# Will this change to a Trainium2 kernel pass its check?

The kernel runs 3 model parts in a row (granite350, mixerl, yuan) on the 8 cores of one Trainium2 chip. It is written with Tile and Bass and kept as a source tree under src/, which a build step joins into one file. The check builds it, runs it in the instruction-level simulator with the race detector on, and compares the outputs with a reference. The source before the change passes.

## The change

~~~diff
--- a/src/granite350/mlp.py
+++ b/src/granite350/mlp.py
@@ -103,7 +103,7 @@
 def output(S, nc, k, e):
     m, own = k.g, rows(e, True)
     k.y0_ready = []
-    for n, (line, eng) in enumerate(((S.dve, nc.vector), (S.pool, nc.gpsimd))):
+    for n, (line, eng) in enumerate((((S.dve, nc.vector), (S.pool, nc.gpsimd))[e], (S.pool, nc.gpsimd))):
         half = slice(512 * n, 512 * n + 512)
         k.y0_ready.append((line, line.settle(eng.tensor_tensor(m.y0[own, half], m.got[own, half], m.x1[own, half], op=ALU.add))))
         S.leave(line, m.y0, m.got, m.x1)
--- a/src/mixerl/channels.py
+++ b/src/mixerl/channels.py
@@ -51,12 +51,12 @@
 def first(S, nc, k):
     m, c, ar = k.m, k.consts, k.arena
     k.hT_ready = {}
-    scaled = yuan_fold.scale(S, nc, k, range(4, 8))
     for j in C.FIRST:
         came, power = factor(S, nc, k, j)
         S.pe.wait(S.dve, came)
         warm.keep(S, nc, k, 5, 10)
         turn(S, nc, k, j, norm(S, nc, k, j, power))
+    scaled = yuan_fold.scale(S, nc, k, range(4, 8))
     normed = norm(S, nc, k, 2, factor(S, nc, k, 2)[1])
     S.dve.wait(S.act, scaled)
     yuan_fold.add(S, nc, k, range(4, 8))
--- a/src/mixerl/order.py
+++ b/src/mixerl/order.py
@@ -16,14 +16,13 @@
         mlp.late_up(S, nc, k)
         S.pool.mark(nc.gpsimd.tensor_copy(k.consts.ident32[:], k.consts.ident[:]))
         S.leave(S.pool, k.consts.ident, k.consts.ident32)
-    k.stream.batch("y_in011", sent=(m.hn, g.y0))
+    k.stream.batch("y_in010", sent=(m.hn, g.y0))
     with section("mixer_tokens") as S:
         tokens.run(S, nc, k)
     for out, src in zip(m.x2full, m.x2b):
         ex.gather_rows(out, src)
     with section("granite_late_down") as S:
         mlp.late_down(S, nc, k)
-    ex.pair((g.got[mlp.rows(mlp.LATE, True), :], g.part[mlp.rows(mlp.LATE, False), :]))
     warm.waiting(k, 5, 20)
     k.stream.batch("y_in111", sent=m.x2b)
     with section("mixer_channels") as S:
@@ -32,11 +31,11 @@
         ex.scatter(m.got[j], m.part[j])
     with section("mixer_last") as S:
         channels.last(S, nc, k)
-        mlp.output(S, nc, k, mlp.LATE)
         yuan_fold.add(S, nc, k, (2, 3))
     with section("mixer_output") as S:
         output.first(S, nc, k)
     ex.send(m.y1[0][:], m.y1o[0][:], repeat="R p t f -> S p t R f")
+    ex.pair((g.got[mlp.rows(mlp.LATE, True), :], g.part[mlp.rows(mlp.LATE, False), :]))
     k.stream.batch("y_down1", sent=m.y1o[0:1])
     with section("yuan_fold") as S:
         yuan_fold.run(S, nc, k, range(8, 11))
--- a/src/setup.py
+++ b/src/setup.py
@@ -34,9 +34,8 @@
     granite_plan.loads_down(k.stream, k.w)
     yuan_plan.loads_in(k.stream, yw, ((0, 0, 0), (0, 0, 1)))
     mixer_plan.loads(k.stream, mw, "m_tok")
-    yuan_plan.loads_in(k.stream, yw, ((0, 1, 0),))
     mixer_plan.loads(k.stream, mw, "m_down")
-    yuan_plan.loads_in(k.stream, yw, ((0, 1, 1), *((1, g, h) for g in range(2) for h in range(2))))
+    yuan_plan.loads_in(k.stream, yw, ((0, 1, 0), (0, 1, 1), *((1, g, h) for g in range(2) for h in range(2))))
     yuan_plan.loads_down(k.stream, yw)
     k.beats = Beats(tc)
     k.sems = {n: tc.alloc_semaphore(f"in_{n}") for n in ("x", "cos", "sin", "gains", "late", "last", "rows", *k.rows)}
--- a/src/yuan/order.py
+++ b/src/yuan/order.py
@@ -1,3 +1,4 @@
+from src.granite350 import mlp
 from src.mixerl import channels
 from src.mixerl import output as mixer_output
 from src.yuan import config as C
@@ -9,6 +10,8 @@
         hidden.run(S, nc, k)
         for h in range(2):
             hidden.down(S, nc, k, 0, h, first=True)
+    with section("granite_late_output") as S:
+        mlp.output(S, nc, k, mlp.LATE)
     ex.gather(y.y0[:], k.g.y0[:])
     part(k, 0)
     part(k, 1)
~~~

## Review

The change moves the LATE exchange pair, mlp.output, one scale call and the loading order of the weights. This first read asks what src/mixerl/order.py holds around these moves: which sections, batches and exchanges stand there?

~~~text
$ cat -n src/mixerl/order.py | sed -n '1,60p'
1	from src.common import warm
2	from src.granite350 import mlp
3	from src.granite350.config import EARLY
4	from src.mixerl import channels, hand, output, tokens
5	from src.mixerl import config as C
6	from src.yuan import fold as yuan_fold
7	def run(k):
8	    nc, g, m, ex, section = k.nc, k.g, k.m, k.ex, k.beats.section
9	    own = dict(rearrange="R (j i) (S f) -> S (i R) j f", sizes={"i": 16})
10	    with section("mixer_hand") as S:
11	        mlp.output(S, nc, k, mlp.EARLY)
12	        hand.run(S, nc, k)
13	    ex.send(m.ht[:], m.hn[0:EARLY, :], **own)
14	    ex.send(m.xt[:], g.y0[0:EARLY, :], **own)
15	    with section("granite_late_up") as S:
16	        mlp.late_up(S, nc, k)
17	        S.pool.mark(nc.gpsimd.tensor_copy(k.consts.ident32[:], k.consts.ident[:]))
18	        S.leave(S.pool, k.consts.ident, k.consts.ident32)
19	    k.stream.batch("y_in011", sent=(m.hn, g.y0))
20	    with section("mixer_tokens") as S:
21	        tokens.run(S, nc, k)
22	    for out, src in zip(m.x2full, m.x2b):
23	        ex.gather_rows(out, src)
24	    with section("granite_late_down") as S:
25	        mlp.late_down(S, nc, k)
26	    ex.pair((g.got[mlp.rows(mlp.LATE, True), :], g.part[mlp.rows(mlp.LATE, False), :]))
27	    warm.waiting(k, 5, 20)
28	    k.stream.batch("y_in111", sent=m.x2b)
29	    with section("mixer_channels") as S:
30	        channels.first(S, nc, k)
31	    for j in C.FIRST:
32	        ex.scatter(m.got[j], m.part[j])
33	    with section("mixer_last") as S:
34	        channels.last(S, nc, k)
35	        mlp.output(S, nc, k, mlp.LATE)
36	        yuan_fold.add(S, nc, k, (2, 3))
37	    with section("mixer_output") as S:
38	        output.first(S, nc, k)
39	    ex.send(m.y1[0][:], m.y1o[0][:], repeat="R p t f -> S p t R f")
40	    k.stream.batch("y_down1", sent=m.y1o[0:1])
41	    with section("yuan_fold") as S:
42	        yuan_fold.run(S, nc, k, range(8, 11))
43	        yuan_fold.on_pe(S, nc, k, range(11, 16))
~~~

Order.py shows the pair at line 26 and mlp.output LATE at line 35, ahead of yuan_fold.add for 2 and 3 and of the exchange send at line 39. This read asks what mlp.py does and what memory it touches.

~~~text
$ cat -n src/granite350/mlp.py | sed -n '1,80p'
1	from src.common import transpose
2	from src.common.matmul import accumulate
3	from src.common.types import ACT, ALU, BF
4	from src.granite350 import config as C
5	EARLY, LATE = 0, 1
6	BANKS = dict(w_gate=(0, 1), w_up=(2, 3), flip=(4, 5), down=(6, 7))
7	def rows(e, own):
8	    a = 64 * (e if own else 1 - e)
9	    return slice(a, a + 64)
10	def factors(S, nc, k):
11	    small, fr = k.g.small, k.g.fr
12	    S.dve.settle(nc.vector.tensor_copy(small[:, 8:10], k.r2.broadcast_to((128, 2))))
13	    for e in (EARLY, LATE):
14	        last = nc.vector.tensor_copy(small[rows(e, False), 8 + e : 9 + e], fr[rows(e, False), :])
15	    k.factors_ready = S.dve.mark(last)
16	    S.leave(S.dve, fr, small)
17	def factor(k, e):
18	    return k.g.small[:, 8 + e : 9 + e]
19	def products(S, nc, k, e, name, ready=()):
20	    x, marks = k.g.xT[e], []
21	    for h in range(2):
22	        w = k.stream.tiles[f"{name}{h}"]
23	        if ready:
24	            S.pe.wait(S.dve, ready[h])
25	        for n in range(2):
26	            pairs = [(x[:, 4 * h + i, :], w[:, i, 512 * n : 512 * n + 512]) for i in range(4)]
27	            marks.append(accumulate(S, nc, k.arena.bank(BANKS[name][n]), pairs, first=h == 0, last=h == 1))
28	    S.leave(S.pe, x, *[k.stream.tiles[f"{name}{h}"] for h in range(2)], k.arena.pairs[BANKS[name][0] // 2])
29	    return marks[2:]
30	def gate(S, nc, k, e, marks):
31	    done = []
32	    for n in range(2):
33	        S.act.wait(S.pe, marks[n])
34	        done.append(S.act.mark(nc.scalar.activation(k.g.sg[n][:], k.arena.bank(BANKS["w_gate"][n]), ACT.Silu, scale=factor(k, e))))
35	    S.leave(S.act, k.g.small, *k.g.sg, k.arena.pairs[BANKS["w_gate"][0] // 2])
36	    return done
37	def up(S, nc, k, e, marks, gated):
38	    done = []
39	    for n in range(2):
40	        S.dve.wait(S.pe, marks[n])
41	        S.dve.wait(S.act, gated[n])
42	        bank = k.arena.bank(BANKS["w_up"][n])
43	        done.append(S.dve.mark(nc.vector.scalar_tensor_tensor(k.g.hid[n][:], bank, factor(k, e), k.g.sg[n][:], op0=ALU.mult, op1=ALU.mult)))
44	    return done
45	def flip(S, nc, k, e, n, ready, line, copy):
46	    m = k.g
47	    out = k.arena.bank(BANKS["flip"][n]).bitcast(BF)
48	    S.pe.wait(S.dve, ready)
49	    units = m.hid[n][:].rearrange("p (c i) -> p i c", i=4)
50	    t = transpose.blocks(S, nc, k.consts.ident, [out[:, 128 * i : 128 * i + 128] for i in range(4)], [units[:, i, :] for i in range(4)])
51	    line.wait(S.pe, t)
52	    return line, line.mark(copy(m.hidT[:, 2 * e + n].rearrange("p k t -> p (k t)"), out[:, 0:512]))
53	def down(S, nc, k, e, n, ready=((), ())):
54	    for f in range(2):
55	        w = k.stream.tiles[f"w_down{f}"]
56	        if ready[f]:
57	            S.pe.wait(*ready[f])
58	        pairs = [(k.g.hidT[:, 2 * e + f, i, :], w[:, i, 512 * n : 512 * n + 512]) for i in range(4)]
59	        mark = accumulate(S, nc, k.arena.bank(BANKS["down"][n]), pairs, first=f == 0, last=f == 1)
60	    return mark
61	def evacuate(S, nc, k, e, n, mark):
62	    m, half, bank = k.g, slice(512 * n, 512 * n + 512), k.arena.bank(BANKS["down"][n])
63	    own, other = rows(e, True), rows(e, False)
64	    S.act.wait(S.pe, mark)
65	    S.act.mark(nc.scalar.activation(m.part[other, half], bank[other, :], ACT.Copy, scale=C.RESIDUAL))
66	    S.dve.wait(S.pe, mark)
67	    S.dve.mark(nc.vector.scalar_tensor_tensor(m.x1[own, half], bank[own, :], C.RESIDUAL, m.x1[own, half], op0=ALU.mult, op1=ALU.add))
68	def early(S, nc, k, came, turned):
69	    m, ar = k.g, k.arena
70	    ready = [S.dve.mark(nc.vector.tensor_copy(m.xT[0][:, 4 * h : 4 * h + 4, 64:128], m.xr[0][:, 4 * h : 4 * h + 4, :])) for h in range(2)]
71	    came()
72	    factors(S, nc, k)
73	    S.act.mark(nc.scalar.copy(m.xT[1][:, :, 0:64], m.xr[1][:]))
74	    S.leave(S.act, m.xT[1], m.xr[1])
75	    marks = products(S, nc, k, EARLY, "w_gate", ready)
76	    S.act.wait(S.dve, k.factors_ready)
77	    gated = gate(S, nc, k, EARLY, marks)
78	    hid = up(S, nc, k, EARLY, products(S, nc, k, EARLY, "w_up"), gated)
79	    ready = [flip(S, nc, k, EARLY, n, hid[n], line, copy) for n, (line, copy) in enumerate(((S.act, nc.scalar.copy), (S.dve, nc.vector.tensor_copy)))]
80	    turned()
~~~

The lines of mlp.py up to 80 place the residual sums in m.x1 on DVE. This read asks where the granite tensors got, part, y0 and x1 lie and which of them share a region.

~~~text
$ cat -n src/granite350/plan.py | sed -n '1,80p'
1	from types import SimpleNamespace
2	from src.common.arena import RECV
3	from src.common.types import BF, F32
4	ORDER = "(h p k) -> p h k"
5	def tensors(ar):
6	    def at(cell, name, shape, dtype=BF, at=0):
7	        return ar.cell(cell, "g_" + name, shape, dtype, at)
8	    return SimpleNamespace(
9	        x=at("x", "x", [128, 1024]),
10	        y0=at("y0", "y0", [128, 1024]),
11	        hT=at("hT", "hT", [128, 8, 128]),
12	        rope_a=at("rope_a", "rope_a", [128, 1024], F32),
13	        rope_b=at("rope_b", "rope_b", [128, 1024], F32),
14	        kr=at("kr", "kr", [128, 256]),
15	        v=at("v", "v", [128, 256]),
16	        qr=at("qr", "qr", [128, 1024]),
17	        vx=at("vx", "vx", [128, 8, 4, 65]),
18	        kT=at("kT", "kT", [128, 4, 8, 128]),
19	        kTp=ar.place("g_kTp", [128, 4, 6, 128], BF, RECV + 36928),
20	        qT=at("qT", "qT", [128, 4, 8, 4, 16]),
21	        p=[at("p", f"p{i}", [128, 512], at=1024 * i) for i in range(4)],
22	        mixT=at("mixT", "mixT", [128, 2, 4, 128]),
23	        mixN=at("mixN", "mixN", [128, 2, 4, 2, 64]),
24	        small=at("small", "small", [128, 64], F32),
25	        mrow=at("small", "mrow", [128, 16], at=256),
26	        junk0=at("mixT", "junk0", [128, 1024]),
27	        x1=at("rope_a", "x1", [128, 1024], F32),
28	        hidT=at("rope_b", "hidT", [128, 4, 4, 128]),
29	        x1b=at("qr", "x1b", [128, 1024]),
30	        xs=[at(cell, f"xs{e}", [128, 8, 64]) for e, cell in enumerate(("xo", "part"))],
31	        xr=[ar.place(f"g_xr{e}", [128, 8, 64], BF, RECV + 28736 + 1024 * e) for e in range(2)],
32	        xT=[at("hT", "xT0", [128, 8, 128]), at("qT", "xT1", [128, 8, 128], at=2048)],
33	        got=ar.place("g_got", [128, 1024], BF, RECV),
34	        fr=ar.place("g_fr", [128, 1], F32, RECV + 30784),
35	        fo=at("small2", "fo", [128, 1], F32, 448),
36	        sg=[at("p", f"sg{i}", [128, 512], F32, 2048 * i) for i in range(2)],
37	        hid=[at("mixN", f"hid{i}", [128, 512], at=1024 * i) for i in range(2)],
38	        junk=at("qT", "junk", [128, 1024]),
39	        part=at("xs", "part", [128, 1024]),
40	        kall=ar.place("g_kall", [128, 8, 256], BF, RECV),
41	        vall=ar.place("g_vall", [128, 8, 256], BF, RECV + 4096),
42	    )
43	def tile(x, t):
44	    return x.rearrange("p (h c k) -> p h k c", h=2, k=4)[:, t // 4, t % 4, :]
45	def loads(stream, w):
46	    def rows(name, h, cols=slice(0, 1024)):
47	        return w[name].rearrange("(h p k) n -> p h k n", h=2, k=4)[:, h, :, cols]
48	    def narrow(name):
49	        part = (w[name].rearrange("(h p k) n -> p h (k n)", h=2, k=4), lambda t: t[:].rearrange("p (h k) n -> p h (k n)", h=2))
50	        stream.add(name, [128, 8, 256], [part])
51	    def queries(n):
52	        parts = [(rows("w_q", h, slice(512 * n, 512 * n + 512)), lambda t, h=h: t[:, 4 * h : 4 * h + 4, :]) for h in range(2)]
53	        stream.add(f"w_q{n}", [128, 8, 512], parts)
54	    narrow("w_k")
55	    queries(0)
56	    narrow("w_v")
57	    queries(1)
58	    wo = w["w_o"].rearrange("(kp kv g e) n -> kp kv e g n", kp=2, kv=2, g=4)
59	    for kp in range(2):
60	        stream.add(f"w_o{kp}", [128, 4, 1024], [(wo[kp, kv], lambda t, kv=kv: t[64 * kv : 64 * kv + 64]) for kv in range(2)])
61	    for name in ("w_gate", "w_up"):
62	        for h in range(2):
63	            stream.add(f"{name}{h}", [128, 4, 1024], [(rows(name, h), lambda t: t[:])])
64	def loads_down(stream, w):
65	    down = w["w_down"].rearrange("(f p k) n -> f p k n", f=2, k=4)
66	    for f in range(2):
67	        stream.add(f"w_down{f}", [128, 4, 1024], [(down[f], lambda t: t[:])])
~~~

The granite plan puts g_got at RECV for 2048 bytes, g_part in cell xs, g_x1 in cell rope_a and g_y0 in cell y0. This read asks which yuan tensors lie in those ranges.

~~~text
$ cat -n src/yuan/plan.py | sed -n '1,39p'
1	from types import SimpleNamespace
2	from src.common.arena import RECV
3	from src.common.types import BF, F32
4	from src.yuan import config as C
5	def tensors(ar):
6	    def at(cell, name, shape, dtype=BF, at=0):
7	        return ar.cell(cell, "y_" + name, shape, dtype, at)
8	    def recv(at, name, shape):
9	        return ar.place("y_" + name, shape, BF, RECV + at)
10	    return SimpleNamespace(
11	        yT=at("rope_b", "yT", [128, 8, 256]),
12	        rt=at("qr", "rt", [128, 2, 128], F32),
13	        rb=at("qr", "rb", [128, 256], F32, 1024),
14	        junk=[at("xs", "junk0", [128, 1024]), at("xo", "junk1", [128, 1024])],
15	        hid=at("rope_a", "hid", [128, 6, 256]),
16	        tg=[at("mixT", f"tg{i}", [128, 256], F32, 1024 * i) for i in range(2)],
17	        tu=[at("mixN", f"tu{i}", [128, 256], F32, 1024 * i) for i in range(2)],
18	        sg=[at("x", f"sg{i}", [128, 256], F32, 1024 * i) for i in range(2)],
19	        part=[at("kT", f"part{i}", [128, 1024], at=2048 * i) for i in range(4)],
20	        out=[at("vx", f"out{i}", [128, 128], at=3072 + 256 * i) for i in range(4)],
21	        small=at("small", "small", [128, 8], F32),
22	        diag=[at(cell, f"diag{i}", [128, 2, 128], at=a + 512 * (i % 4)) for i in range(5) for cell, a in [(("kT", 6144), ("qr", 0))[i // 4]]],
23	        got=[recv(28736 + 2048 * i, f"got{i}", [128, 8, 128]) for i in range(4)],
24	        y0=recv(36928, "y0all", [128, 7, 1024]),
25	        y2=[recv(2048 * i, f"y2all{i}", [128, 8, 128]) for i in range(4)],
26	    )
27	def loads_in(stream, w, tiles):
28	    for q, g, h in tiles:
29	        rows = w[("w_gate", "w_up")[q]].rearrange("(h p i) n -> h p i n", h=2, i=8)[h]
30	        stream.add(f"y_in{q}{g}{h}", [128, 4, C.OWN], [(rows[:, 4 * g : 4 * g + 4, :], lambda t: t[:])])
31	def loads_down(stream, w):
32	    for i, slot in ((0, 11), (2, 12), (1, 10)):
33	        parts = []
34	        for q in range(2):
35	            a, n = C.HID[2 * i + q]
36	            parts.append((w["w_down"][a : a + n, :], lambda t, q=q, n=n: t[0:n, q, :]))
37	            if n < 128:
38	                parts.append((w["w_down"][0 : 128 - n, :], lambda t, q=q, n=n: t[n:128, q, :]))
39	        stream.add(f"y_down{i}", [128, 2, C.DIM], parts, slot=slot)
~~~

The change also reorders stream.add calls through setup.py and renames a batch limit in order.py. This read asks how stream.py turns names and order into slots, batches and waits.

~~~text
$ cat -n src/common/stream.py | sed -n '1,34p'
1	from src.common.arena import SLOT, SLOTS
2	from src.common.types import BF
3	RINGS = 16
4	class Stream:
5	    def __init__(self, arena, tc):
6	        self.tc, self.nc, self.arena, self.n, self.batches = tc, tc.nc, arena, 0, 0
7	        self.sems = [tc.alloc_semaphore(f"ring{i}") for i in range(RINGS)]
8	        self.plan, self.tiles = [], {}
9	    def add(self, name, shape, parts, slot=None):
10	        self.plan.append((name, shape, parts, len(self.plan) % SLOTS if slot is None else slot))
11	    def batch(self, *items, sent=()):
12	        self.batches += 1
13	        done = {}
14	        with self.tc.tile_critical(name=f"stream{self.batches}", done=done):
15	            if sent:
16	                self.nc.sync.clobber_nop([self.nc.sync.lower_ap(b[:]) for b in sent])
17	            for item in items:
18	                for eng, tile, sem, copies in self._upto(item) if isinstance(item, str) else [item]:
19	                    for out, src in copies:
20	                        eng.dma_start(out=out, in_=src).then_inc(sem, 16)
21	                    done.setdefault((sem, 16 * len(copies)), []).extend([tile[:], *(b[:] for b in sent)])
22	                    sent = ()
23	    def place(self, name):
24	        _, shape, parts, slot = next(each for each in self.plan if each[0] == name)
25	        if name not in self.tiles:
26	            self.tiles[name] = self.arena.place(name, shape, BF, SLOT * slot)
27	        return self.tiles[name]
28	    def _upto(self, last):
29	        name = None
30	        while name != last:
31	            name, shape, parts, slot = self.plan[self.n]
32	            tile = self.place(name)
33	            yield self.nc.sync, tile, self.sems[self.n % RINGS], [(part(tile), src) for src, part in parts]
34	            self.n += 1
~~~

The stream orders depend on setup.py, which the change edits. This read asks the full order of loads, the buffers declared as remote, and the semaphores allocated there.

~~~text
$ cat -n src/setup.py | sed -n '1,47p'
1	from types import SimpleNamespace
2	from src.common.arena import CONST, RECV, Arena, Region
3	from src.common.consts import Consts
4	from src.common.exchange import Exchange
5	from src.common.section import Beats
6	from src.common.stream import Stream
7	from src.common.types import BF
8	from src.granite350 import config as granite_config
9	from src.granite350 import plan as granite_plan
10	from src.mixerl import plan as mixer_plan
11	from src.yuan import plan as yuan_plan
12	def build(tc, ins, stack):
13	    nc = tc.nc
14	    k = SimpleNamespace(nc=nc)
15	    k.arena = ar = Arena(nc, stack)
16	    k.w = {n.removeprefix("granite350_"): v for n, v in ins.items() if n.startswith("granite350_")}
17	    mw = {n.removeprefix("mixerl_"): v for n, v in ins.items() if n.startswith("mixerl_")}
18	    yw = {n.removeprefix("yuan_"): v for n, v in ins.items() if n.startswith("yuan_")}
19	    k.g, k.m, k.y = granite_plan.tensors(ar), mixer_plan.tensors(ar), yuan_plan.tensors(ar)
20	    region = Region(ar, CONST, RECV)
21	    k.consts = c = Consts(region, granite_config.BIG)
22	    k.cos, k.sin = region("cos", [128, 32], BF, 2), region("sin", [128, 32], BF, 2)
23	    k.g_t, k.b_t, k.b_dn = (region(n, [128, 128], BF, 2) for n in ("g_t", "b_t", "b_dn"))
24	    k.b_c16 = region("b_c16", [128, 8], BF, 2)
25	    k.rows = {"g_t": (k.g_t, mw["g_t0"]), "b_t": (k.b_t, mw["b_t0"]), "b_dn": (k.b_dn, mw["b_c0down"])}
26	    k.g_a, k.g_m = (c.gain(k.w[n], granite_plan.ORDER) for n in ("g_a", "g_m"))
27	    k.g_c, k.b_c = (c.gain(mw[n], "(p k) -> p k") for n in ("g_c0", "b_c0"))
28	    k.g_y = [c.gain(yw["g_m"][1024 * h : 1024 * h + 1024], "(p k) -> p k") for h in range(2)]
29	    k.b_tu, k.b_td, k.b_up = (c.turned(v) for v in (mw["b_tu0"], mw["b_td0"], mw["b_c0up"]))
30	    k.ss1, k.r1, k.ss2, k.r2 = (k.g.small[:, i : i + 1] for i in range(4))
31	    k.stream = Stream(ar, tc)
32	    granite_plan.loads(k.stream, k.w)
33	    mixer_plan.loads(k.stream, mw, "m_up")
34	    granite_plan.loads_down(k.stream, k.w)
35	    yuan_plan.loads_in(k.stream, yw, ((0, 0, 0), (0, 0, 1)))
36	    mixer_plan.loads(k.stream, mw, "m_tok")
37	    yuan_plan.loads_in(k.stream, yw, ((0, 1, 0),))
38	    mixer_plan.loads(k.stream, mw, "m_down")
39	    yuan_plan.loads_in(k.stream, yw, ((0, 1, 1), *((1, g, h) for g in range(2) for h in range(2))))
40	    yuan_plan.loads_down(k.stream, yw)
41	    k.beats = Beats(tc)
42	    k.sems = {n: tc.alloc_semaphore(f"in_{n}") for n in ("x", "cos", "sin", "gains", "late", "last", "rows", *k.rows)}
43	    g, m, y = k.g, k.m, k.y
44	    buffers = [g.kall, g.vall, *g.xr, g.fr, g.got, m.xt, m.ht, *m.x2full, *m.got, *m.y1, *y.got, y.y0, *y.y2]
45	    stack.enter_context(tc.manual_schedule())
46	    k.ex = Exchange(tc, stack, buffers, 26)
47	    return k
~~~

Two hazards are now named: g_x1 and y_hid share rope_a, and the stream order. This read asks where hidden.run writes y_hid relative to the moved mlp.output.

~~~text
$ cat -n src/yuan/hidden.py | sed -n '1,66p'
1	from src.common.matmul import accumulate
2	from src.common.types import ACT, ALU
3	from src.yuan import config as C
4	from src.yuan import norm
5	RING = (0, 1, 3)
6	def run(S, nc, k):
7	    m, ar = k.y, k.arena
8	    k.hid_done, marks = [], {}
9	    w = [[k.stream.tiles[f"y_in{q}{g}0"] for g in range(2)] for q in range(2)]
10	    def product(b, q):
11	        a, n = C.HID[b]
12	        if b >= 3:
13	            S.pe.wait(S.dve, k.hid_done[b - 3])
14	        out = ar.bank(2 * RING[b % 3] + q)[0:n, 0:256]
15	        for g in range(2):
16	            S.pe.wait(*k.yT_ready[g])
17	            marks[b, q] = accumulate(S, nc, out, [(w[q][g][:, i, a : a + n], m.yT[:, 4 * g + i, :]) for i in range(4)], first=g == 0, last=g == 1)
18	    pad_units(S, nc, k)
19	    S.dve.wait(S.pool, S.pool.n)
20	    for b in range(3):
21	        product(b, 0)
22	    norm.factors(S, nc, k)
23	    for b in range(3):
24	        product(b, 1)
25	    S.dve.wait(S.act, k.rb_ready)
26	    for b, (a, n) in enumerate(C.HID):
27	        gate, up = (ar.bank(2 * RING[b % 3] + q)[0:n, 0:256] for q in range(2))
28	        tg, tu, sg = (x[b % 2][0:n, :] for x in (m.tg, m.tu, m.sg))
29	        S.dve.wait(S.pe, marks[b, 0])
30	        S.act.wait(S.dve, S.dve.mark(nc.vector.tensor_tensor(tg, gate, m.rb[0:n, :], op=ALU.mult)))
31	        s = S.act.mark(nc.scalar.activation(sg, tg, ACT.Silu))
32	        S.dve.wait(S.pe, marks[b, 1])
33	        S.dve.settle(nc.vector.tensor_tensor(tu, up, m.rb[0:n, :], op=ALU.mult))
34	        S.dve.wait(S.act, s)
35	        k.hid_done.append(S.dve.mark(nc.vector.tensor_tensor(m.hid[0:n, b, :], tu, sg, op=ALU.mult)))
36	        if b + 3 < len(C.HID):
37	            for q in range(2):
38	                product(b + 3, q)
39	    pairs = [ar.pairs[i] for i in RING]
40	    S.leave(S.pe, m.yT, *w[0], *w[1], *pairs)
41	    S.leave(S.act, *m.sg, *m.tg)
42	    S.leave(S.dve, m.rb, m.hid, *m.tg, *m.tu, *m.sg, *pairs)
43	def down(S, nc, k, t, h, first=False):
44	    m, ar = k.y, k.arena
45	    last = len(C.HID) - 1
46	    for n, q in enumerate((2 * h, 2 * h + 1)):
47	        bank = ar.bank(4 * (1 - t) + q)
48	        for b in range(last + 1):
49	            w = k.stream.tiles[f"y_down{b // 2}"]
50	            if first:
51	                S.pe.wait(S.dve, k.hid_done[b])
52	            inst = nc.tensor.matmul(bank, lhsT=m.hid[:, b, 128 * t : 128 * t + 128], rhs=w[:, b % 2, 512 * q : 512 * q + 512], start=b == 0, stop=b == last)
53	        line, copy = ((S.act, nc.scalar.copy), (S.dve, nc.vector.tensor_copy))[n]
54	        line.wait(S.pe, S.pe.mark(inst))
55	        line.mark(copy(m.part[2 * t + h][:, 512 * n : 512 * n + 512], bank))
56	    pair = ar.pairs[2 * (1 - t) + h]
57	    S.leave(S.pe, m.hid, *[k.stream.tiles[f"y_down{i}"] for i in range(3)], pair)
58	    S.leave(S.act, m.part[2 * t + h], pair)
59	    S.leave(S.dve, m.part[2 * t + h], pair)
60	def pad_units(S, nc, k):
61	    _zeros(S, nc, k.y.hid[:, 5, :])
62	    S.leave(S.pool, k.y.hid)
63	def _zeros(S, nc, rows):
64	    S.pool.wait(S.pool, S.pool.n)
65	    for a, b in ((32, 64), (64, 128)):
66	        S.pool.settle(nc.gpsimd.memset(rows[a:b], 0.0))
~~~

This read asks where yuan/fold.py writes and reads, including scale and add, and which engine each uses.

~~~text
$ cat -n src/yuan/fold.py | sed -n '1,51p'
1	from src.common.types import ACT, ALU
2	PARTS = [(q, g, i) for q in range(2) for g in range(2) for i in range(4)]
3	def _gains(k, u):
4	    _, g, i = PARTS[u]
5	    return [k.g_y[h][:, 4 * g + i : 4 * g + i + 1] for h in range(2)]
6	def _halves(k, u):
7	    q, g, i = PARTS[u]
8	    tiles = [k.stream.tiles[f"y_in{q}{g}{h}"] for h in range(2)]
9	    return tiles, [t[:, i, :] for t in tiles], _gains(k, u)
10	def scale(S, nc, k, units):
11	    for u in units:
12	        tiles, (_, second), gains = _halves(k, u)
13	        done = S.act.mark(nc.scalar.activation(second, second, ACT.Copy, scale=gains[1]))
14	        S.leave(S.act, tiles[1], k.consts.cols)
15	    return done
16	def add(S, nc, k, units):
17	    for u in units:
18	        tiles, (first, second), gains = _halves(k, u)
19	        S.dve.mark(nc.vector.scalar_tensor_tensor(first, first, gains[0], second, op0=ALU.mult, op1=ALU.add))
20	        S.leave(S.dve, *tiles, k.consts.cols)
21	def run(S, nc, k, units):
22	    for u in units:
23	        S.dve.wait(S.act, scale(S, nc, k, (u,)))
24	        add(S, nc, k, (u,))
25	def section(k, units, line):
26	    with k.beats.section(f"yuan_{line.__name__}{units[0]}") as S:
27	        line(S, k.nc, k, units)
28	def diagonals(S, nc, k, units):
29	    for n, u in enumerate(units):
30	        for h, gain in enumerate(_gains(k, u)):
31	            last = nc.vector.tensor_scalar(k.y.diag[n][:, h, :], k.consts.ident[:], gain, None, op0=ALU.mult)
32	    S.dve.mark(last)
33	    S.leave(S.dve, *k.y.diag, k.consts.ident, k.consts.cols)
34	def on_pe(S, nc, k, units):
35	    lines = (S.act, nc.scalar.copy), (S.dve, nc.vector.tensor_copy)
36	    for n, u in enumerate(units):
37	        tiles, halves, _ = _halves(k, u)
38	        line, copy = lines[n % 2]
39	        if n > 1:
40	            S.pe.wait(line, line.n)
41	        marks = []
42	        for cols in (slice(0, 512), slice(512, 688)):
43	            out = k.arena.pairs[n % 2][:, cols]
44	            for h, half in enumerate(halves):
45	                last = nc.tensor.matmul(out, lhsT=k.y.diag[n][:, h, :], rhs=half[:, cols], start=h == 0, stop=h == 1)
46	            marks.append((out, cols, S.pe.mark(last)))
47	        for out, cols, mark in marks:
48	            line.wait(S.pe, mark)
49	            line.mark(copy(halves[0][:, cols], out))
50	        S.leave(S.pe, *tiles, k.y.diag[n], k.arena.pairs[n % 2])
51	        S.leave(line, tiles[0], k.arena.pairs[n % 2])
~~~

The change moves yuan_fold.scale within channels.first. This read asks what channels.first and last touch and in which engine order.

~~~text
$ cat -n src/mixerl/channels.py | sed -n '1,80p'
1	from src.common import norms, transpose, warm
2	from src.common.matmul import accumulate
3	from src.common.types import ACT, BF, F32
4	from src.mixerl import config as C
5	from src.yuan import fold as yuan_fold
6	NORM_BANKS = (6, 7, 0)
7	def factor(S, nc, k, j):
8	    stats = k.m.small[:, 16 * j : 16 * j + 2]
9	    came = S.dve.mark(nc.vector.bn_aggr(stats, k.m.x2full[j][:, :, 128:140].bitcast(F32)))
10	    S.pool.wait(S.dve, came)
11	    return came, norms.rsqrt(S, nc, stats[:, 1:2], stats[:, 1:2], 1.0, C.EPS, norms.half(k.m.small))
12	def norm(S, nc, k, j, powered):
13	    m = k.m
14	    S.dve.wait(S.pool, powered)
15	    return S.dve.mark(norms.apply(nc, m.hj[j][:].rearrange("p (c f) -> p c f", c=8), m.x2full[j][:, :, 0:128], m.small[:, 16 * j : 16 * j + 2]))
16	def turn(S, nc, k, j, normed):
17	    m, c = k.m, k.consts
18	    S.pe.wait(S.dve, normed)
19	    out = k.arena.bank(NORM_BANKS[j]).bitcast(BF)
20	    cols = m.hj[j][:].rearrange("p (q i) -> p i q", i=8)
21	    t = transpose.blocks(S, nc, c.ident, [out[:, 128 * i : 128 * i + 128] for i in range(8)], [cols[:, i, :] for i in range(8)])
22	    line, copy = ((S.act, nc.scalar.copy), (S.dve, nc.vector.tensor_copy))[j > 0]
23	    line.wait(S.pe, t)
24	    k.hT_ready[j] = (line, line.mark(copy(m.hT[:, :, 128 * j : 128 * j + 128], out.rearrange("p (i t) -> p i t", i=8))))
25	def up(S, nc, k, group):
26	    m, ar = k.m, k.arena
27	    w = k.stream.tiles["m_up"]
28	    for j in group:
29	        S.pe.wait(*k.hT_ready[j])
30	    cols = slice(128 * group[0], 128 * group[-1] + 128)
31	    k.gelu_done = []
32	    for n in range(4):
33	        out = ar.bank(n)[:, 0 : 128 * len(group)]
34	        t = accumulate(S, nc, out, [(w[:, i, 128 * n : 128 * n + 128], m.hT[:, i, cols]) for i in range(8)])
35	        S.act.wait(S.pe, t)
36	        k.gelu_done.append(S.act.mark(nc.scalar.activation(m.gc[:, n, cols], out, ACT.Gelu_apprx_tanh, bias=m.b_up[:, n : n + 1])))
37	def down(S, nc, k, j):
38	    m, ar = k.m, k.arena
39	    w = k.stream.tiles["m_down"]
40	    for mark in k.gelu_done:
41	        S.pe.wait(S.act, mark)
42	    for n in range(2):
43	        out = ar.bank(4 + 2 * (j % 2) + n)
44	        t = accumulate(S, nc, out, [(m.gc[:, q, 128 * j : 128 * j + 128], w[:, q, 512 * n : 512 * n + 512]) for q in range(4)])
45	        line, copy = ((S.act, nc.scalar.copy), (S.dve, nc.vector.tensor_copy))[n]
46	        line.wait(S.pe, t)
47	        line.mark(copy(m.part[j][:, 4 * n : 4 * n + 4, :], out.rearrange("p (c f) -> p c f", c=4)))
48	    S.leave(S.pe, m.gc, w, ar.pairs[2 + j % 2])
49	    S.leave(S.act, m.part[j], ar.pairs[2 + j % 2])
50	    S.leave(S.dve, m.part[j], ar.pairs[2 + j % 2])
51	def first(S, nc, k):
52	    m, c, ar = k.m, k.consts, k.arena
53	    k.hT_ready = {}
54	    scaled = yuan_fold.scale(S, nc, k, range(4, 8))
55	    for j in C.FIRST:
56	        came, power = factor(S, nc, k, j)
57	        S.pe.wait(S.dve, came)
58	        warm.keep(S, nc, k, 5, 10)
59	        turn(S, nc, k, j, norm(S, nc, k, j, power))
60	    normed = norm(S, nc, k, 2, factor(S, nc, k, 2)[1])
61	    S.dve.wait(S.act, scaled)
62	    yuan_fold.add(S, nc, k, range(4, 8))
63	    up(S, nc, k, C.FIRST)
64	    S.pe.wait(S.act, k.gelu_done[0])
65	    turn(S, nc, k, 2, normed)
66	    yuan_fold.scale(S, nc, k, (2, 3))
67	    for j in C.FIRST:
68	        down(S, nc, k, j)
69	    k.gelu_done = []
70	    S.leave(S.pe, m.hT, c.ident, c.zeros, k.stream.tiles["m_up"], *ar.pairs[0:2], *m.hj)
71	    S.leave(S.act, m.hT, m.gc, m.b_up, *ar.pairs[0:2])
72	    S.leave(S.dve, *m.x2full, m.hT, m.small, *ar.pairs[0:2], *m.hj)
73	    S.leave(S.pool, m.small)
74	def last(S, nc, k):
75	    m, ar = k.m, k.arena
76	    k.hT_ready = {j: (S.act, 0) for j in C.LAST}
77	    up(S, nc, k, C.LAST)
78	    k.gelu_done = []
79	    nc.scalar.preload_act_table(ACT.Silu)
80	    S.leave(S.pe, m.hT, m.gc, k.stream.tiles["m_up"], *ar.pairs[0:2])
~~~

hidden.run writes y_hid on DVE at line 35 of hidden.py ahead of the moved output, and g_x1 and y_hid both start at rope_a. This grep asks whether the interpreter or race detector holds a check of reads against the tensor that last wrote, under words for reading another tensor's data.

~~~text
$ grep -rnE '(last written|written by another|another tensor|other tensor|different tensor|uninitialized|never written|not written)' lib/concourse
(library or docs, not printed)
~~~

The grep pointed to bass_interp_rust.pyi lines 453 to 465 for a check of reads against the tensor that last wrote. This read asks what that check raises on and whether it is on by default.

~~~text
$ cat -n lib/concourse/bass_interp_rust.pyi | sed -n '448,470p'
(library or docs, not printed)
~~~

The stub answered: by default the check raises when a read meets unwritten bytes or bytes of another tensor; it can be turned off for a run that does not test data values. This read asks how many rows yuan/config.py gives each hidden unit, hence which partitions of y_hid are overwritten.

~~~text
$ cat -n src/yuan/config.py | sed -n '1,5p'
1	DIM, HALF, OWN = 2048, 1024, 688
2	EPS = 1e-6
3	TILES = 2
4	HID = [(128 * i, min(128, OWN - 128 * i)) for i in range(6)]
5	UNITS = [(t, h) for t in range(TILES) for h in range(2)]
~~~

yuan/config.py answered: units 0 to 4 have 128 rows, unit 5 has 48 (688 minus 640), so DVE writes 128 partitions of y_hid for units 0 to 4 before the moved output reads g_x1. The question for the run is whether that read stops it, since the stub says such reads raise by default.

## Verdict

1. The change moves mlp.output LATE (mlp.py 103-109) from mixer_last to behind yuan_hidden, moves its pair, puts both LATE halves on Pool, moves scale and reorders m_down and y_in010.
2. Before, g_x1 was read in mixer_last, and mixer runs ahead of yuan, so that read preceded the y_hid writes.
3. Now hidden.py 35 writes y_hid first. Granite plan 27 puts g_x1 at rope_a for 4096 bytes; yuan plan 15 puts y_hid there with 6 * 256 * 2 = 3072 bytes. config.py 4 gives 128 rows for units 0 to 4, so rows 64:128 are covered. Output half 0 reads bytes 0 to 2048 of g_x1, which lie inside units 0 to 3. The stub bass_interp_rust.pyi 461-462 says a read of another tensor's bytes raises by default.
4. Stream order: m_down gets index 16; y_in010 index 17; y_in011 index 18, loaded by the y_in111 batch ahead of channels.first. In channels.first, scale on ACT still precedes the DVE wait (line 61), so no cycle shows.
5. The g_x1 read weighs most and should fire: bad read.

Forecast: bad read.

## The check

~~~text
tile_stack_granite350_mixerl_yuan.py: 42 modules, 1472 lines
E   concourse.bass_interp.WorkerFailure: Worker process crashed during simulation: 1 (exit code 1), 2 (exit code 1), 3 (exit code 1), 4 (exit code 1), 5 (exit code 1), 6 (exit code 1), 7 (exit code 1), 8 (exit code 1)
E   Worker 1 raised RuntimeError: Attempt to read data for sbuf tensor timed_kernel/g_x1_115 (id: 28) accessed memory that's potentially conflicting with
E     - timed_kernel/y_hid_169 (debug: Some(OpDebugInfo(OpDebugInfoData { op_name: None, tensorizer_id: None, filename: Some("tile_stack_granite350_mixerl_yuan.py"), lineno: Some(55), bass_funcname: Some("common_arena__Arena.place"), kernel_name: Some("test_tile_stack_granite350_mixerl_yuan:timed_kernel"), 
E    [len(self.mem_ids) = 153]
E   caused by RuntimeError: in instruction I-2685: OpDebugInfo(OpDebugInfoData { op_name: None, tensorizer_id: None, filename: Some("tile_stack_granite350_mixerl_yuan.py"), lineno: Some(917), bass_funcname: Some("granite350_mlp__output"), kernel_name: Some("test_tile_stack_granite350_mixerl_yuan:timed_kernel"), 
E   (The other workers' errors are in this exception's `raised`, and on stderr.)
1 failed
~~~

## Finding the cause

The check answered: mlp.output raised on g_x1, in conflict with y_hid. rope_a holds both by the plans. This look asks which lines of src name the cells p and qT or place tensors wide, to see whether a cell other than rope_a is free for y_hid.

~~~text
$ grep -rnE '"p"|"qT"|wide=True|\.cell\(|\.place\(' src
src/common/arena.py:28:        return self.place(name, shape, dtype, a + at)
src/common/arena.py:38:        t = self.arena.place(name, shape, dtype, self.at)
src/common/stream.py:26:            self.tiles[name] = self.arena.place(name, shape, BF, SLOT * slot)
src/common/stream.py:32:            tile = self.place(name)
src/granite350/plan.py:7:        return ar.cell(cell, "g_" + name, shape, dtype, at)
src/granite350/plan.py:19:        kTp=ar.place("g_kTp", [128, 4, 6, 128], BF, RECV + 36928),
src/granite350/plan.py:20:        qT=at("qT", "qT", [128, 4, 8, 4, 16]),
src/granite350/plan.py:21:        p=[at("p", f"p{i}", [128, 512], at=1024 * i) for i in range(4)],
src/granite350/plan.py:31:        xr=[ar.place(f"g_xr{e}", [128, 8, 64], BF, RECV + 28736 + 1024 * e) for e in range(2)],
src/granite350/plan.py:32:        xT=[at("hT", "xT0", [128, 8, 128]), at("qT", "xT1", [128, 8, 128], at=2048)],
src/granite350/plan.py:33:        got=ar.place("g_got", [128, 1024], BF, RECV),
src/granite350/plan.py:34:        fr=ar.place("g_fr", [128, 1], F32, RECV + 30784),
src/granite350/plan.py:36:        sg=[at("p", f"sg{i}", [128, 512], F32, 2048 * i) for i in range(2)],
src/granite350/plan.py:38:        junk=at("qT", "junk", [128, 1024]),
src/granite350/plan.py:40:        kall=ar.place("g_kall", [128, 8, 256], BF, RECV),
src/granite350/plan.py:41:        vall=ar.place("g_vall", [128, 8, 256], BF, RECV + 4096),
src/mixerl/plan.py:6:        return ar.cell(cell, "m_" + name, shape, dtype, at, wide)
src/mixerl/plan.py:8:        return ar.place("m_" + name, shape, BF, RECV + at)
src/mixerl/plan.py:12:        hT=at("qT", "hT", [128, 8, 384], wide=True),
src/yuan/plan.py:7:        return ar.cell(cell, "y_" + name, shape, dtype, at)
src/yuan/plan.py:9:        return ar.place("y_" + name, shape, BF, RECV + at)
~~~

In the mixer plan m_hT is 8 * 384 * 2 = 6144 bytes wide in the 4096-byte cell qT, so it reaches 2048 bytes on into the next cell, p. This look asks where hT is accessed, to see whether it is dead when y_hid is written.

~~~text
$ grep -rnE '\.hT\b|hT_ready' src
src/granite350/query.py:16:        S.dve.wait(S.pe, accumulate(S, nc, ar.bank(3 + kv)[:, 0:256], [(m.hT[:, i, :], w_q[:, i, cols]) for i in range(8)]))
src/granite350/query.py:21:    S.dve.wait(S.pe, accumulate(S, nc, ar.bank(5)[:, 0:256], [(m.hT[:, i, :], w_v[:, i, :]) for i in range(8)]))
src/granite350/query.py:25:    S.leave(S.pe, m.hT, m.qr, c.ident, c.zeros, *ar.pairs, w_q, w_v)
src/granite350/query.py:26:    S.leave(S.dve, m.hT, m.rope_a, m.rope_b, m.qr, m.qT, m.small, k.cos, k.sin, *ar.pairs)
src/granite350/query.py:36:    return accumulate(S, nc, k.arena.bank(bank), [(k.g.hT[:, i, :], wq[:, i, :]) for i in range(8)])
src/granite350/front.py:53:        flipped.append(S.dve.mark(nc.vector.tensor_tensor(m.hT[:, 4 * h : 4 * h + 4, :], src, gain, op=ALU.mult)))
src/granite350/front.py:58:        done = accumulate(S, nc, ar.bank(2)[:, 0:256], [(m.hT[:, i, :], w[:, i, :]) for i in range(4 * h, 4 * h + 4)], first=h == 0, last=h == 1)
src/granite350/attention.py:27:    S.leave(S.pe, m.hT, k.stream.tiles["w_q1"], m.kall, m.kT, m.kTp, m.qT, m.mrow, m.vx, m.qr, m.mixN, c.ident, c.zeros, *m.p)
src/mixerl/channels.py:24:    k.hT_ready[j] = (line, line.mark(copy(m.hT[:, :, 128 * j : 128 * j + 128], out.rearrange("p (i t) -> p i t", i=8))))
src/mixerl/channels.py:29:        S.pe.wait(*k.hT_ready[j])
src/mixerl/channels.py:34:        t = accumulate(S, nc, out, [(w[:, i, 128 * n : 128 * n + 128], m.hT[:, i, cols]) for i in range(8)])
src/mixerl/channels.py:53:    k.hT_ready = {}
src/mixerl/channels.py:70:    S.leave(S.pe, m.hT, c.ident, c.zeros, k.stream.tiles["m_up"], *ar.pairs[0:2], *m.hj)
src/mixerl/channels.py:71:    S.leave(S.act, m.hT, m.gc, m.b_up, *ar.pairs[0:2])
src/mixerl/channels.py:72:    S.leave(S.dve, *m.x2full, m.hT, m.small, *ar.pairs[0:2], *m.hj)
src/mixerl/channels.py:76:    k.hT_ready = {j: (S.act, 0) for j in C.LAST}
src/mixerl/channels.py:80:    S.leave(S.pe, m.hT, m.gc, k.stream.tiles["m_up"], *ar.pairs[0:2])
~~~

The granite plan puts g_p and g_sg in cell p. This look asks where sg and p are accessed in the whole of src, to see the last use ahead of yuan_hidden.

~~~text
$ grep -rnE '\.sg\b|\.p\b' src
src/granite350/probs.py:33:    st.exp_done[q] = S.act.mark(nc.scalar.activation(m.p[q % 4][:], bank, ACT.Exp, scale=C.SCORE_SCALE))
src/granite350/probs.py:47:            last = nc.tensor.matmul(out[:, t, :], lhsT=m.p[q % 4][:, a : a + 128], rhs=m.vx[:, b, kv, :], start=first, stop=end)
src/granite350/mlp.py:34:        done.append(S.act.mark(nc.scalar.activation(k.g.sg[n][:], k.arena.bank(BANKS["w_gate"][n]), ACT.Silu, scale=factor(k, e))))
src/granite350/mlp.py:35:    S.leave(S.act, k.g.small, *k.g.sg, k.arena.pairs[BANKS["w_gate"][0] // 2])
src/granite350/mlp.py:43:        done.append(S.dve.mark(nc.vector.scalar_tensor_tensor(k.g.hid[n][:], bank, factor(k, e), k.g.sg[n][:], op0=ALU.mult, op1=ALU.mult)))
src/granite350/mlp.py:84:    S.leave(S.dve, m.xT[0], m.xr[0], m.x1, m.hidT, *m.hid, *m.sg, m.small, *ar.pairs)
src/granite350/mlp.py:94:    S.leave(S.dve, *m.hid, *m.sg, m.small, ar.pairs[1])
src/granite350/attention.py:27:    S.leave(S.pe, m.hT, k.stream.tiles["w_q1"], m.kall, m.kT, m.kTp, m.qT, m.mrow, m.vx, m.qr, m.mixN, c.ident, c.zeros, *m.p)
src/granite350/attention.py:28:    S.leave(S.act, m.kT, m.qT, *m.p)
src/yuan/hidden.py:28:        tg, tu, sg = (x[b % 2][0:n, :] for x in (m.tg, m.tu, m.sg))
src/yuan/hidden.py:41:    S.leave(S.act, *m.sg, *m.tg)
src/yuan/hidden.py:42:    S.leave(S.dve, m.rb, m.hid, *m.tg, *m.tu, *m.sg, *pairs)
~~~

The output printed by the check names I-2685 in mlp.output and workers 1 to 8. This look asks whether check.log names further conflicting tensors beside y_hid, or other tensors than g_x1.

~~~text
$ grep -rnE 'Attempt to read|timed_kernel/|RaceCondition' check.log
33:RuntimeError: Attempt to read data for sbuf tensor timed_kernel/g_x1_115 (id: 28) accessed memory that's potentially conflicting with
53:RuntimeError: Attempt to read data for sbuf tensor timed_kernel/g_x1_115 (id: 28) accessed memory that's potentially conflicting with
73:RuntimeError: Attempt to read data for sbuf tensor timed_kernel/g_x1_115 (id: 28) accessed memory that's potentially conflicting with
93:RuntimeError: Attempt to read data for sbuf tensor timed_kernel/g_x1_115 (id: 28) accessed memory that's potentially conflicting with
113:RuntimeError: Attempt to read data for sbuf tensor timed_kernel/g_x1_115 (id: 28) accessed memory that's potentially conflicting with
133:RuntimeError: Attempt to read data for sbuf tensor timed_kernel/g_x1_115 (id: 28) accessed memory that's potentially conflicting with
153:RuntimeError: Attempt to read data for sbuf tensor timed_kernel/g_x1_115 (id: 28) accessed memory that's potentially conflicting with
173:RuntimeError: Attempt to read data for sbuf tensor timed_kernel/g_x1_115 (id: 28) accessed memory that's potentially conflicting with
190:E   Worker 1 raised RuntimeError: Attempt to read data for sbuf tensor timed_kernel/g_x1_115 (id: 28) accessed memory that's potentially conflicting with
191:E     - timed_kernel/y_hid_169 (debug: Some(OpDebugInfo(OpDebugInfoData { op_name: None, tensorizer_id: None, filename: Some("tile_stack_granite350_mixerl_yuan.py"), lineno: Some(55), bass_funcname: Some("common_arena__Arena.place"), kernel_name: Some("test_tile_stack_granite350_m
~~~

check.log answered: each listed raise names g_x1 as the tensor read, and no third tensor is listed. The three greps answered: cell p is named by granite plan lines 21 and 36 in src, m_hT reaches into it, and the last accesses are in late_up and channels.last. Will y_hid run in cell p?

The simulator names g_x1, read by mlp.output, against y_hid. Granite plan line 27 and yuan plan line 15 both place at offset 0 of cell rope_a; y_hid takes 6 * 256 * 2 = 3072 of the 4096 bytes of g_x1. The old order read g_x1 in mixer_last, before yuan started. The change put mlp.output LATE into granite_late_output, behind yuan_hidden, whose hidden.py line 35 and pad_units write y_hid. So the first 3072 bytes of rows 64:128 of g_x1 were already overwritten when Pool read them. Cell p has 4096 bytes and no yuan tensor. g_sg in it is last read by late_up; the 2048 bytes that m_hT reaches into it are last read in channels.last, which lists m_hT for Tile at line 80.

~~~diff
--- a/src/yuan/plan.py
+++ b/src/yuan/plan.py
@@ -12,7 +12,7 @@
         rt=at("qr", "rt", [128, 2, 128], F32),
         rb=at("qr", "rb", [128, 256], F32, 1024),
         junk=[at("xs", "junk0", [128, 1024]), at("xo", "junk1", [128, 1024])],
-        hid=at("rope_a", "hid", [128, 6, 256]),
+        hid=at("p", "hid", [128, 6, 256]),
         tg=[at("mixT", f"tg{i}", [128, 256], F32, 1024 * i) for i in range(2)],
         tu=[at("mixN", f"tu{i}", [128, 256], F32, 1024 * i) for i in range(2)],
         sg=[at("x", f"sg{i}", [128, 256], F32, 1024 * i) for i in range(2)],
~~~

The kernel likely passes: y_hid in cell p leaves g_x1 whole until granite_late_output, Tile orders the first y_hid write behind the reads of m_hT, and the late output stays behind yuan_hidden. A second fault in the moved pair is possible but less likely.

~~~text
tile_stack_granite350_mixerl_yuan.py: 42 modules, 1472 lines
Relative error of output 0 in the simulator: 1.542e-03
Relative error of output 1 in the simulator: 3.785e-03
Relative error of output 2 in the simulator: 4.881e-03
1 passed
~~~

## Why

In src/granite350/plan.py g_x1 lies at the start of cell rope_a, 4096 bytes per partition; src/yuan/plan.py placed y_hid at the same start, 6 * 256 * 2 = 3072 bytes. The change moved mlp.output for LATE from mixer_last to granite_late_output, behind yuan_hidden, where hidden.run writes y_hid. The late read of g_x1 therefore met bytes that y_hid had overwritten, and the check stopped in mlp.output, naming both tensors. With the single edit that put y_hid in cell p, and the late output still behind yuan_hidden, the kernel passed, which bears out the shared bytes as the cause.

In these runs a shared cell held while y_hid was written after the last read of g_x1, failed once that read came later, and the later read held with y_hid in another cell.

Read before the verdict: src/mixerl/order.py:1-60, src/granite350/mlp.py:1-80, src/granite350/plan.py:1-80, src/yuan/plan.py:1-39, src/common/stream.py:1-34, src/setup.py:1-47, src/yuan/hidden.py:1-66, src/yuan/fold.py:1-51, src/mixerl/channels.py:1-80, lib/concourse/bass_interp_rust.pyi:448-470, src/yuan/config.py:1-5.
